# Will this change to a Trainium2 kernel pass its check?

The kernel runs 3 model parts in a row (falcon3, mt5d, qwen306) on the 8 cores of one Trainium2 chip. It is written with Tile and Bass and kept as a source tree under src/, which a build step joins into one file. The check builds it, runs it in the instruction-level simulator with the race detector on, and compares the outputs with a reference. The source before the change passes.

## The change

~~~diff
--- a/src/falcon3/wo.py
+++ b/src/falcon3/wo.py
@@ -47,5 +47,5 @@
 def send_squares(k):
     k.x.gather(k.f.ssq_all[:], k.f.ssq[:], "R p f -> S (R p) f")
 def send_residual(k):
-    k.x.scatter(k.f.x1_own[:], k.f.x1b[:], "R p S f -> S p R f", block=True)
+    k.x.scatter(k.f.x1_own[:], k.f.x1b[:], "R p S f -> S p R f")
 
--- a/src/mt5d/plan.py
+++ b/src/mt5d/plan.py
@@ -1,21 +1,21 @@
 from src.common.arena import BF16, F32
-from src.common.stages import F_ATT, F_DOWN, F_DOWN2, F_FFN, F_FFN2, F_FRONT, M_CO, M_CROSS, M_FFN, M_MID, M_OUT, M_QKV, M_SELF, Q_ATT, Q_QKV
+from src.common.stages import F_DOWN2, F_FFN, F_FFN2, M_CO, M_CROSS, M_FFN, M_MID, M_OUT, M_QKV, M_SELF, Q_ATT, Q_QKV
 class Plan:
     def __init__(self, a):
         self.w_in = {}
         D = a.region("D")
-        self.mem = D.take("m_mem", [128, 2, 768], BF16, (F_FRONT, F_ATT))
-        self.memT = D.take("m_memT", [128, 6, 160], BF16, (F_FRONT, F_ATT))
-        self.wck = D.take("m_wck", [128, 6, 384], BF16, (F_FRONT, F_ATT))
-        self.wcv = D.take("m_wcv", [128, 6, 384], BF16, (F_FRONT, F_ATT))
+        self.mem = D.take("m_mem", [128, 2, 768], BF16, (F_FFN, M_QKV))
+        self.memT = D.take("m_memT", [128, 6, 160], BF16, (F_FFN, M_QKV))
+        self.wck = D.take("m_wck", [128, 6, 384], BF16, (F_FFN, M_QKV))
+        self.wcv = D.take("m_wcv", [128, 6, 384], BF16, (F_FFN, M_QKV))
         X = a.region("X")
-        self.ck = X.take("m_ck", [128, 3, 160], BF16, (F_ATT, F_DOWN))
-        self.cv = X.take("m_cv", [128, 384], BF16, (F_ATT, F_DOWN))
-        self.cv2 = X.take("m_cv2", [32, 384], BF16, (F_ATT, F_DOWN))
-        D = a.region("D")
-        self.ck_all = D.take("m_ck_all", [128, 8, 480], BF16, (F_FFN, M_CROSS))
-        self.cv_all = D.take("m_cv_all", [128, 8, 384], BF16, (F_FFN, M_CROSS))
-        self.cv_tail = D.take("m_cv_tail", [128, 768], BF16, (F_FFN, M_CROSS))
+        self.ck = X.take("m_ck", [128, 3, 160], BF16, (M_QKV, M_SELF))
+        self.cv = X.take("m_cv", [128, 384], BF16, (M_QKV, M_SELF))
+        self.cv2 = X.take("m_cv2", [32, 384], BF16, (M_QKV, M_SELF))
+        C = a.region("C")
+        self.ck_all = C.take("m_ck_all", [128, 8, 480], BF16, (M_SELF, M_CROSS))
+        self.cv_all = C.take("m_cv_all", [128, 8, 384], BF16, (M_SELF, M_CROSS))
+        self.cv_tail = C.take("m_cv_tail", [128, 768], BF16, (M_SELF, M_CROSS))
         A = a.region("A")
         for n, last in (("wq", M_QKV), ("wk", M_QKV), ("wv", M_QKV), ("wo", M_MID), ("wcq", M_MID)):
             setattr(self, n, A.take("m_" + n, [128, 6, 768], BF16, (F_FFN, last)))
--- a/src/mt5d/qkv.py
+++ b/src/mt5d/qkv.py
@@ -40,7 +40,7 @@
     p = k.m
     k.x.gather(p.k_all[:], p.k[:].rearrange("p i n -> p (i n)"), "R p f -> S p R f")
     for u in range(2):
-        k.x.gather(p.v_all[u][:], p.v[12 * u:12 * u + 12, :], "R p f -> S (R p) f")
+        k.x.gather(p.v_all[u][:], p.v[12 * u:12 * u + 12, :], "R p f -> S (R p) f", block=u == 1)
 def query(k, name, bank, factor=None, sums=None):
     p = k.m
     w = getattr(p, name)
--- a/src/qwen306/plan.py
+++ b/src/qwen306/plan.py
@@ -6,12 +6,12 @@
         B = a.region("B1")
         self.v_past = B.take("q_v_past", [128, 16, 4, 128], BF16, (F_FFN2 + 1, Q_ATT))
         self.k_rows = B.take("q_k_rows", [128, 16, 4, 128], BF16, (F_FFN2 + 1, Q_QKV))
-        C = a.region("C")
-        self.kT = C.take("q_kT", [128, 16, 512], BF16, (M_SELF, Q_ATT))
-        self.gate = C.take("q_gate", [128, 8, 384], BF16, (M_SELF, Q_FFN))
-        self.up = C.take("q_up", [128, 8, 384], BF16, (M_SELF, Q_FFN))
-        self.sum1 = C.take("q_sum1", [128, 8, 128], BF16, (M_CO, Q_OUT))
-        self.sum2 = C.take("q_sum2", [128, 8, 128], BF16, (M_CO, Q_OUT))
+        self.kT = a.region("C", 16).take("q_kT", [128, 16, 512], BF16, (M_SELF, Q_ATT))
+        D = a.region("D")
+        self.gate = D.take("q_gate", [128, 8, 384], BF16, (M_SELF, Q_FFN))
+        self.up = D.take("q_up", [128, 8, 384], BF16, (M_SELF, Q_FFN))
+        self.sum1 = a.region("X").take("q_sum1", [128, 8, 128], BF16, (M_CO, Q_OUT))
+        self.sum2 = a.region("B0", 29.5).take("q_sum2", [128, 8, 128], BF16, (M_CO, Q_OUT))
         A = a.region("A")
         late = (M_SELF, Q_OUT)
         self.wq = A.take("q_wq", [128, 8, 256], BF16, late)
--- a/src/schedule.py
+++ b/src/schedule.py
@@ -23,8 +23,7 @@
         k.c.load_core(k)
         load.qkv(k)
         load.wo(k)
-        m_load.memory(k)
-        load.gate_up(k, 0, "gate")
+        load.gate_up(k, 0)
         k.c.make_rest(k)
         front.run(k, attention.start)
         front.own_x(k)
@@ -36,12 +35,7 @@
         attention.second(k)
     attention.send(k, 1)
     with Section(k):
-        memory.turn(k)
-        warm(k, 4, 4)
-        memory.project(k)
-        k.w.hold(warm(k, 4, 1))
-        load.gate_up(k, 0, "up")
-        warm(k, 4, 9)
+        warm(k, 4, 14)
     for t in range(2):
         with Section(k):
             wo.run(k, t)
@@ -61,6 +55,7 @@
             load.gate_up(k, group)
         load.down(k)
         m_load.first(k, "kvq")
+        m_load.memory(k)
         m_load.second(k)
         ffn.finish(k, lambda: tables(k, SILU))
         down.first(k)
@@ -87,7 +82,9 @@
     memory.send(k)
     with Section(k):
         qkv.query(k, "wq", 4, factor)
-        warm(k, 7, 10)
+        memory.turn(k)
+        warm(k, 1, 2)
+        memory.project(k)
     with Section(k):
         m_attention.run(k)
         out.add_to_x(k, "wo", 7)
~~~

## Review

The change moves the mt5d memory projection later, relocates tiles in regions C, D, X and B0, and changes two block flags. This read of src/schedule.py asks in which order sections, sends and loads are issued before the change.

~~~text
$ cat -n src/schedule.py | sed -n '1,80p'
1	from src.common.consts import Consts
2	from src.common.exchange import Exchange
3	from src.common.kernel import Kernel
4	from src.common.lines import Section
5	from src.common.norms import Columns
6	from src.common.warm import warm
7	from src.falcon3 import attention, down, ffn, front, load, plan, reduce, wo
8	from src.mt5d import attention as m_attention, cross, ffn as m_ffn, load as m_load, memory, out, plan as m_plan, qkv, reduce as m_reduce
9	from src.qwen306 import attention as q_attention, cache, ffn as q_ffn, load as q_load, plan as q_plan, qkv as q_qkv
10	LN_EXP, SILU, GELU = "natural_log_exp_and_others", "silu_and_others", "gelu_apprx_tanh_and_others"
11	def tables(k, name):
12	    k.act.preload_act_table_set(name)
13	def falcon3(k):
14	    p = k.f
15	    with Section(k):
16	        tables(k, LN_EXP)
17	        k.rank = k.pe.partition_id()
18	        load.x(k)
19	        k.c.make(k)
20	        load.gain(k)
21	        load.turn_rows(k)
22	        k.c.load(k)
23	        k.c.load_core(k)
24	        load.qkv(k)
25	        load.wo(k)
26	        m_load.memory(k)
27	        load.gate_up(k, 0, "gate")
28	        k.c.make_rest(k)
29	        front.run(k, attention.start)
30	        front.own_x(k)
31	        warm(k, 7, 2)
32	        attention.first(k)
33	        k.section.uses("PVAG", *k.c.all)
34	    attention.send(k, 0)
35	    with Section(k):
36	        attention.second(k)
37	    attention.send(k, 1)
38	    with Section(k):
39	        memory.turn(k)
40	        warm(k, 4, 4)
41	        memory.project(k)
42	        k.w.hold(warm(k, 4, 1))
43	        load.gate_up(k, 0, "up")
44	        warm(k, 4, 9)
45	    for t in range(2):
46	        with Section(k):
47	            wo.run(k, t)
48	        wo.send(k, t)
49	    with Section(k):
50	        wo.squares(k)
51	        wo.residual(k)
52	        k.w.hold(warm(k, 4, 23))
53	        load.gate_up(k, 1)
54	    wo.send_squares(k)
55	    wo.send_residual(k)
56	    with Section(k):
57	        ffn.start(k, 0)
58	    with Section(k):
59	        ffn.start(k, 1)
60	        for group in (2, 3):
61	            load.gate_up(k, group)
62	        load.down(k)
63	        m_load.first(k, "kvq")
64	        m_load.second(k)
65	        ffn.finish(k, lambda: tables(k, SILU))
66	        down.first(k)
67	        down.product(k, (4, 5))
68	    down.send(k, 0)
69	def mt5d(k):
70	    p = k.m
71	    with Section(k):
72	        down.product(k, range(6, 13))
73	        k.w.hold(k.f.tile_in[9])
74	        m_load.third(k)
75	        q_load.keys(k, 0, 2)
76	    with Section(k):
77	        tables(k, LN_EXP)
78	        qkv.begin(k, reduce.add_up(k, 0, 4, k.V))
79	        qkv.mask(k)
80	        down.product(k, (13,))
~~~

The read showed falcon3 order: memory.turn and memory.project ran after attention.send, and gate_up group 0 was split into gate and up loads. This read asks what order mt5d and qwen306 sections follow after line 80.

~~~text
$ cat -n src/schedule.py | sed -n '76,155p'
76	    with Section(k):
77	        tables(k, LN_EXP)
78	        qkv.begin(k, reduce.add_up(k, 0, 4, k.V))
79	        qkv.mask(k)
80	        down.product(k, (13,))
81	        factor = p.norm.factors(k.bank[5], p.small[0:32, 15:16])
82	        down.product(k, (14, 15))
83	        k.section.uses("VA", p.small)
84	    with Section(k):
85	        qkv.keys_values(k, factor)
86	    qkv.send(k)
87	    memory.send(k)
88	    with Section(k):
89	        qkv.query(k, "wq", 4, factor)
90	        warm(k, 7, 10)
91	    with Section(k):
92	        m_attention.run(k)
93	        out.add_to_x(k, "wo", 7)
94	        p.norm.begin(p.x[:], "mt5d_g_c", p.x_in, p.h)
95	        warm(k, 2, 3)
96	        qkv.query(k, "wcq", 1, sums=0)
97	        k.G.wait(p.q_in)
98	    down.send(k, 1)
99	    memory.tail(k)
100	    with Section(k):
101	        q_load.keys(k, 2, 8)
102	        q_load.front(k)
103	        cross.run(k)
104	        out.add_to_x(k, "wco", 1)
105	        p.norm.begin(p.x[:], "mt5d_g_m", p.x_in)
106	        p.norm.scaled(k.bank[2], p.hn[:], (3, 3))
107	        k.section.uses("V", p.hn)
108	    k.x.gather(p.h_all[:], p.hn[:].rearrange("p i n -> p (i n)"), "R p f -> S p R f")
109	    with Section(k):
110	        tables(k, GELU)
111	        reduce.add_up(k, 1, 4, k.A)
112	    with Section(k):
113	        k.w.hold_for(p.h_all)
114	        q_load.values(k, 0, 5)
115	        m_ffn.run(k)
116	    m_ffn.send(k)
117	def qwen306(k):
118	    p = k.q
119	    with Section(k):
120	        tables(k, LN_EXP)
121	        k.pool.memset(p.qrow[:], 0.0)
122	        k.pool.memset(p.sum2[:], 0.0)
123	        p.zeroed = k.G.up(k.pool.memset(p.qpad[:], 0.0))
124	        warm(k, 5, 2)
125	        k.turner.run(k, 16, (0, 1, 2, 3, 7))
126	        reduce.rows(k, (4, 6))
127	        k.section.uses("G", p.qpad, p.qrow, p.sum2)
128	    reduce.send(k)
129	    with Section(k):
130	        k.w.hold_sent(k.m.next)
131	        q_load.values(k, 5, 8)
132	        q_load.rest(k)
133	        q_qkv.take_x(k, 4)
134	        warm(k, 7, 4)
135	        q_qkv.turn(k, *q_qkv.project(k, 5))
136	        warm(k, 7, 5)
137	        full, s2 = q_attention.scores(k)
138	        done = q_attention.rows(k, full, s2)
139	        warm(k, 5, 7)
140	        q_attention.mixed(k, done)
141	        q_ffn.parts(k, p.wo, p.mix, 2, 2, p.part[0], p.mix_in, p.w_in["wo"])
142	    q_ffn.send(k, p.sum1, p.part[0])
143	    k.is_first = k.sp.partition_id() == 0
144	    reduce.store(k)
145	    with Section(k):
146	        m_reduce.run(k, (3, 4))
147	        warm(k, 7, 4)
148	    m_reduce.send(k)
149	    with Section(k):
150	        p.x_in = q_ffn.total(k, p.sum1, 5, p.x)
151	        p.norm.begin(p.x[:], "qwen306_g_m", p.x_in, p.h)
152	        warm(k, 7, 3)
153	        hid = q_ffn.hidden(k, 6, 0, lambda: tables(k, SILU))
154	        q_ffn.parts(k, p.down, p.hid, 3, 2, p.part[1], hid, p.w_in["down"])
155	        warm(k, 7, 12)
~~~

The first read left the exchange helper unopened. This read of src/common/exchange.py asks what gather, scatter and the block argument do with semaphores.

~~~text
$ cat -n src/common/exchange.py | sed -n '1,80p'
1	from concourse import mybir
2	from concourse.libnrt import ArmIdentity, get_dma_mask_from_physical
3	ARMS = 128
4	def core_of(arm, rank):
5	    first = int(arm) - int(arm) % 8
6	    chip = [ArmIdentity(first + q, n=ARMS) for q in range(8)]
7	    return next(a.pa for a in chip if a.logical % 8 == rank)
8	def route(arm, source, target):
9	    return get_dma_mask_from_physical(core_of(arm, source).phys, core_of(arm, target).phys)
10	class Exchange:
11	    def __init__(self, k, sems, shared):
12	        self.tc = k.tc
13	        self.block = k.tc.collective(replica_groups=[list(range(8))], sems=sems, shared_outs=shared)
14	        self.cc = self.block.__enter__()
15	        self.free = list(self.cc.sems)
16	    def send(self, dst, src, block, **pattern):
17	        sem = self.free.pop(0)
18	        inc = self.cc.remote_dma_broadcast_einops(dst, src, remote_sem=sem, **pattern)
19	        self.cc.wait_inc(sem, inc, acquire=[dst], block_collective=block)
20	    def gather(self, dst, src, pattern, block=False):
21	        self.send(dst, src, block, repeat=pattern)
22	    def scatter(self, dst, src, pattern, block=False):
23	        self.send(dst, src, block, rearrange=pattern)
24	    def to_first(self, dst, slot, src):
25	        sem = self.free.pop(0)
26	        for arm in self.tc.SwitchCoreId([mybir.EngineType.Pool], n=ARMS):
27	            rank, target = arm.logical % 8, core_of(arm, 0)
28	            self.cc.remote_dma(slot(rank), src, remote_sem=sem, pid=target.pnc, routing_id=target.rid,
29	                               dma_engine_mask=route(arm, rank, 0))
30	            if rank == 0:
31	                self.cc.wait_inc(sem, sum(route(arm, r, 0).bit_count() for r in range(8)), acquire=[dst])
32	    def close(self):
33	        self.block.__exit__(None, None, None)
~~~

The diff moves memory.turn and memory.project behind memory.send; both stay ahead of memory.tail. This read of src/mt5d/memory.py asks which engines, banks and tiles each of them uses.

~~~text
$ cat -n src/mt5d/memory.py | sed -n '1,80p'
1	from src.common.arena import BF16
2	from src.common.tokens import pairs
3	def turn(k):
4	    p, c = k.m, k.c
5	    p.memT_in = []
6	    k.P.wait(*p.w_in["mem"])
7	    for t, n, bank, line, copy in ((0, 128, 7, k.V, k.dve.tensor_copy), (1, 32, 6, k.A, k.act.copy)):
8	        b = k.bank[bank].bitcast(BF16)
9	        for j in range(6):
10	            full = k.pe.transpose(b[:, n * j:n * j + n], p.mem[0:n, t, pairs(j)], c.ident[0:n, 0:n])
11	        line.wait(k.P.up(full))
12	        p.memT_in.append(line.up(copy(p.memT[:, :, 128 * t:128 * t + n], b[:, 0:6 * n].rearrange("p (j n) -> p j n", j=6))))
13	    k.section.uses("P", p.mem, p.memT, c.ident)
14	    k.section.uses("VA", k.bank[6], k.bank[7])
15	def project(k):
16	    p = k.m
17	    k.P.wait(*p.memT_in, *p.w_in["wck"], *p.w_in["wcv"])
18	    b = k.bank[6]
19	    for m in range(3):
20	        for j in range(6):
21	            mm = k.pe.matmul(b[:, 160 * m:160 * m + 160], p.wck[:, j, 128 * m:128 * m + 128], p.memT[:, j, :],
22	                             start=m == 0 and j == 0, stop=j == 5, skip_group_check=True)
23	    p.keys_done = k.P.up(mm)
24	    k.V.wait(p.keys_done)
25	    k.V.up(k.dve.tensor_copy(p.ck[:], b[:, 0:480].rearrange("p (m n) -> p m n", m=3)))
26	    for t, n, dst, bank in ((0, 128, p.cv, 7), (1, 32, p.cv2, 5)):
27	        b = k.bank[bank]
28	        for j in range(6):
29	            mm = k.pe.matmul(b[0:n, 0:384], p.memT[:, j, 128 * t:128 * t + n], p.wcv[:, j, :], start=j == 0, stop=j == 5)
30	        k.A.wait(k.P.up(mm))
31	        k.A.up(k.act.copy(dst[:], b[0:n, 0:384]))
32	    k.section.uses("P", p.wck, p.wcv, p.memT)
33	    k.section.uses("VA", p.ck, p.cv, p.cv2, k.bank[5], k.bank[6], k.bank[7])
34	def send(k):
35	    p = k.m
36	    k.x.gather(p.ck_all[:], p.ck[:].rearrange("p m n -> p (m n)"), "R p f -> S p R f")
37	    k.x.gather(p.cv_all[:], p.cv[:], "R p f -> S p R f")
38	    k.x.gather(k.tail_all[:, :], p.cv2[:], "R p f -> S (R p) f")
39	def tail(k):
40	    p = k.m
41	    k.sp.dma_start(out=p.cv_tail[:].rearrange("p (a f) -> p a f", a=2), in_=k.tail_all[:, :].rearrange("(a p) f -> p a f", a=2))
42	def keys(k, h, lo, hi):
43	    m, i = h // 2, h % 2
44	    a, j = m // 3, m % 3
45	    return k.m.ck_all[64 * i:64 * i + 64, 4 * a:4 * a + 4, 160 * j + lo:160 * j + hi]
46	def values(k, h, tile):
47	    if tile == 4:
48	        return k.m.cv_tail[:, 64 * h:64 * h + 64]
49	    return k.m.cv_all[:, 4 * (h // 6) + tile, 64 * (h % 6):64 * (h % 6) + 64]
~~~

The block flag moved from send_residual to the value gather in qkv.send. This read of src/mt5d/qkv.py asks which banks, engines and tiles the query, keys_values and send functions use.

~~~text
$ cat -n src/mt5d/qkv.py | sed -n '1,70p'
1	from src.common.kernel import ACT, ALU
2	from src.common.products import columns, plain
3	def begin(k, y0):
4	    p = k.m
5	    src = k.f.y0T[:, 0:6, :]
6	    p.norm.begin(src, "mt5d_g_a", y0, p.h)
7	    k.G.wait(y0)
8	    p.x_in = k.G.up(k.pool.tensor_copy(p.x[:], src))
9	    k.section.uses("AVG", k.f.y0T, p.x)
10	def mask(k):
11	    c = k.c
12	    k.dve.tensor_scalar(k.m.mask[:], c.key_at[:], c.core[:, 0:1], -1.0e30, ALU.is_gt, ALU.mult)
13	    k.section.uses("V", k.m.mask, c.key_at, c.core)
14	def factored(k, out, bank, full, factor):
15	    n = out.shape[2]
16	    k.V.wait(full, factor)
17	    b = k.bank[bank][:, 0:192].rearrange("p (i n) -> p i n", i=6)[:, :, 0:n]
18	    return k.V.up(k.dve.tensor_tensor(out, b, k.m.r[:, 0:n].unsqueeze(1).to_broadcast([128, 6, n]), ALU.mult))
19	def keys_values(k, factor):
20	    p = k.m
21	    k.P.wait(p.norm.ready, *p.w_in["wk"])
22	    keys = factored(k, p.k[:], 6, columns(k, k.bank[6], p.wk, p.h, 6, 6, 32, plain), factor)
23	    col = p.small[0:32, 15:16]
24	    for bank, lo, hi in ((7, 0, 512), (5, 512, 768)):
25	        b = k.bank[bank]
26	        k.P.wait(*p.w_in["wv"])
27	        for j in range(6):
28	            mm = k.pe.matmul(b[0:32, 0:hi - lo], p.h[:, j, :], p.wv[:, j, lo:hi], start=j == 0, stop=j == 5)
29	        full = k.P.up(mm)
30	        if bank == 7:
31	            k.V.wait(full, factor)
32	            k.V.up(k.dve.tensor_scalar(p.v[:, lo:hi], b[0:32, 0:hi - lo], col, None, ALU.mult))
33	        else:
34	            k.A.wait(full, factor)
35	            k.A.up(k.act.activation(p.v[:, lo:hi], b[0:32, 0:hi - lo], ACT.Copy, scale=col))
36	    k.section.uses("P", p.h, p.wk, p.wv)
37	    k.section.finish(keys, p.k)
38	    k.section.uses("VA", p.v, p.small, p.r, k.bank[5], k.bank[6], k.bank[7])
39	def send(k):
40	    p = k.m
41	    k.x.gather(p.k_all[:], p.k[:].rearrange("p i n -> p (i n)"), "R p f -> S p R f")
42	    for u in range(2):
43	        k.x.gather(p.v_all[u][:], p.v[12 * u:12 * u + 12, :], "R p f -> S (R p) f")
44	def query(k, name, bank, factor=None, sums=None):
45	    p = k.m
46	    w = getattr(p, name)
47	    if sums is not None:
48	        factor = p.norm.factors(k.bank[sums])
49	    k.P.wait(p.norm.ready, *p.w_in[name])
50	    p.q_in = factored(k, p.q[:], bank, columns(k, k.bank[bank], w, p.h, 6, 6, 32, plain), factor)
51	    k.section.uses("P", w, p.h)
52	    k.section.uses("V", p.q, p.r, k.bank[bank])
~~~

ck, cv and cv2 are gathered by memory.send at memory.py lines 34-38, and the diff leaves that call ahead of turn and project; ck_all and cv_all, the targets of two of its gathers, move from D to C. This read asks which tiles the rest of src/schedule.py lists as shared outputs.

~~~text
$ cat -n src/schedule.py | sed -n '155,200p'
155	        warm(k, 7, 12)
156	    k.x.to_first(p.sum2[:], lambda r: p.sum2[:, r, :], p.part[1][:])
157	    with Section(k):
158	        y2 = q_ffn.total(k, p.sum2, 3, p.y2T)
159	        q_ffn.rows(k, y2, (5, 6))
160	    m_reduce.store(k)
161	    q_ffn.store(k)
162	def run(tc, ins, outs):
163	    k = Kernel(tc, ins, outs)
164	    k.c = Consts(k)
165	    k.f, k.m, k.q = plan.Plan(k.arena), m_plan.Plan(k.arena), q_plan.Plan(k.arena)
166	    f, m, q = k.f, k.m, k.q
167	    m.norm = Columns(k, 6, 32, 768, m.sq, m.hg, m.r)
168	    q.norm = Columns(k, 8, 16, 1024, q.sq, q.hg, q.r)
169	    k.turner = cache.Turner(k)
170	    into = (*f.mix_all, *f.x1_all, f.ssq_all, f.x1_own, *f.part_in, m.k_all, *m.v_all, m.ck_all, m.cv_all, m.h_all, m.part_in, m.next_in, q.sum1, q.sum2)
171	    k.x = Exchange(k, 22, [t[:] for t in into] + [t[:, :] for t in (k.y0_all, k.y1_all, k.tail_all)])
172	    with tc.manual_schedule():
173	        falcon3(k)
174	        mt5d(k)
175	        qwen306(k)
176	    k.x.close()
~~~

The schedule shows memory.send before turn and project in the changed order, so the gather may read ck before any write. This grep asks whether the library refuses or reports a read of unwritten or foreign SBUF.

~~~text
$ grep -rnE 'never written|uninitiali|unwritten|read before|not been written|stale' lib/concourse
(library or docs, not printed)
~~~

The unwritten-read grep pointed to check_uninitialized_reads at timeline_sim.py line 176. This grep asks what the interpreter does at such a read by a DMA.

~~~text
$ grep -rnE 'ninitialized|require_finite|require_nnan|mark_unwritten|poison' lib/concourse/bass_interp.py
(library or docs, not printed)
~~~

This grep asks where the library takes block_collective, since the block flag moved.

~~~text
$ grep -rnE 'REBASE|(RING|ring)_[A-Za-z_]*(CAP|cap|DESC|desc|SIZE|size)[A-Za-z_]*\b.*=|block_collective.*:' lib/concourse
(library or docs, not printed)
~~~

This grep over src asks whether another tile of region X is written before memory.send, which would give ck's bytes a writer.

~~~text
$ grep -rnE 'region\("(X|D|C|B0)"|\.slab|"X"' src
src/qwen306/plan.py:9:        C = a.region("C")
src/common/arena.py:3:REGIONS = {"K": 7, "A": 48, "B0": 32, "B1": 32, "C": 32, "D": 15, "E": 18, "S": 21, "X": 2.5}
src/common/arena.py:15:        self.slab = nc.alloc_sbuf_tensor("slab", [128, self.total], mybir.dt.uint8)
src/mt5d/plan.py:6:        D = a.region("D")
src/mt5d/plan.py:11:        X = a.region("X")
src/mt5d/plan.py:15:        D = a.region("D")
src/mt5d/plan.py:22:        B = a.region("B0")
src/falcon3/plan.py:13:        B = a.region("B0"), a.region("B1")
src/falcon3/plan.py:15:        self.down = a.region("C").take("f_down", [128, 8, 2048], BF16, (F_FRONT, M_QKV))
~~~

Region X holds nothing but ck, cv and cv2 before the gather, and the library grep pointed to tile.py lines 656-778. This read asks what block_collective means there.

~~~text
$ cat -n lib/concourse/tile.py | sed -n '715,794p'
(library or docs, not printed)
~~~

tile.py lines 745-752 showed that a wait with block_collective=True holds later sends of the same collective until its semaphore reaches the count, so the v_all wait likely orders peers' f_down reads before ck_all sends. This grep asks how the simulator reports an unwritten read by a DMA.

~~~text
$ grep -rnE 'ninitiali[sz]ed|unwritten|nnan|poison' lib/concourse/bass_interp_rust.pyi
(library or docs, not printed)
~~~

bass_interp_rust.pyi lines 453-465 showed that the uninitialized-read check is on by default and raises on unwritten bytes or another tensor's. The question now is what the check of the changed kernel reports for the gather of m_ck issued before project.

## Verdict

1. The change moves turn and project into the query section, but memory.send keeps its place directly ahead of that section.
2. Before: schedule.py lines 38-41 ran project, whose copies write ck, cv and cv2 (memory.py lines 25 and 31), long before line 87 sent them.
3. Now: that send gathers the three sources (memory.py lines 36-38) while nothing has written them.
4. The grep of regions in the source before the change shows X opened in mt5d/plan.py line 11 only, and the change adds q_sum1 there, live from M_CO; its first writer is project. With check_uninitialized_reads on, as it is by default, a read of unwritten bytes raises (bass_interp_rust.pyi lines 453-465). This risk weighs most and likely fires.
5. ck_all over f_down in C: peers' v_all arrivals follow their keys_values, traced after down.product(14, 15); the blocking wait holds the same collective's later sends until the count is reached (tile.py lines 745-752). Likely closed.
6. The outcome is a bad read of m_ck.

Forecast: bad read.

## The check

~~~text
tile_stack_falcon3_mt5d_qwen306.py: 41 modules, 1729 lines
E   concourse.bass_interp.WorkerFailure: Worker process crashed during simulation: 1 (exit code 1), 2 (exit code 1), 3 (exit code 1), 4 (exit code 1), 6 (exit code 1), 7 (exit code 1)
E   Worker 1 raised RuntimeError: Attempt to read data for sbuf tensor timed_kernel/m_ck_177 (id: 90) accessed memory that's uninitialized [len(self.mem_ids) = 184]
E   caused by RuntimeError: in instruction I-1864: OpDebugInfo(OpDebugInfoData { op_name: None, tensorizer_id: None, filename: Some("tile_stack_falcon3_mt5d_qwen306.py"), lineno: Some(273), bass_funcname: Some("common_exchange__Exchange.send"), kernel_name: Some("test_tile_stack_falcon3_mt5d_qwen306:timed_kernel"), 
E   (The other workers' errors are in this exception's `raised`, and on stderr.)
1 failed
~~~

## Finding the cause

The check answered the question: m_ck was read unwritten in Exchange.send. This read asks how the changed src/schedule.py orders memory.send, turn and project.

~~~text
$ cat -n src/schedule.py | sed -n '48,100p'
48	    wo.send_squares(k)
49	    wo.send_residual(k)
50	    with Section(k):
51	        ffn.start(k, 0)
52	    with Section(k):
53	        ffn.start(k, 1)
54	        for group in (2, 3):
55	            load.gate_up(k, group)
56	        load.down(k)
57	        m_load.first(k, "kvq")
58	        m_load.memory(k)
59	        m_load.second(k)
60	        ffn.finish(k, lambda: tables(k, SILU))
61	        down.first(k)
62	        down.product(k, (4, 5))
63	    down.send(k, 0)
64	def mt5d(k):
65	    p = k.m
66	    with Section(k):
67	        down.product(k, range(6, 13))
68	        k.w.hold(k.f.tile_in[9])
69	        m_load.third(k)
70	        q_load.keys(k, 0, 2)
71	    with Section(k):
72	        tables(k, LN_EXP)
73	        qkv.begin(k, reduce.add_up(k, 0, 4, k.V))
74	        qkv.mask(k)
75	        down.product(k, (13,))
76	        factor = p.norm.factors(k.bank[5], p.small[0:32, 15:16])
77	        down.product(k, (14, 15))
78	        k.section.uses("VA", p.small)
79	    with Section(k):
80	        qkv.keys_values(k, factor)
81	    qkv.send(k)
82	    memory.send(k)
83	    with Section(k):
84	        qkv.query(k, "wq", 4, factor)
85	        memory.turn(k)
86	        warm(k, 1, 2)
87	        memory.project(k)
88	    with Section(k):
89	        m_attention.run(k)
90	        out.add_to_x(k, "wo", 7)
91	        p.norm.begin(p.x[:], "mt5d_g_c", p.x_in, p.h)
92	        warm(k, 2, 3)
93	        qkv.query(k, "wcq", 1, sums=0)
94	        k.G.wait(p.q_in)
95	    down.send(k, 1)
96	    memory.tail(k)
97	    with Section(k):
98	        q_load.keys(k, 2, 8)
99	        q_load.front(k)
100	        cross.run(k)
~~~

This read of src/mt5d/attention.py asks which banks and tiles run after the query section.

~~~text
$ cat -n src/mt5d/attention.py | sed -n '1,60p'
1	from src.common import softmax
2	from src.common.arena import BF16
3	from src.common.kernel import ALU, X
4	from src.common.warm import warm
5	from src.mt5d.config import SCALE
6	def scores(k, g):
7	    p = k.m
8	    b = k.bank[g]
9	    k.P.wait(p.q_in)
10	    for i in range(4):
11	        h = 4 * g + i
12	        half = slice(64 * (h % 2), 64 * (h % 2) + 64)
13	        keys = p.k_all[half, :, 24 * (h // 2):24 * (h // 2) + 24]
14	        mm = k.pe.matmul(b[32 * i:32 * i + 32, 0:192].rearrange("p (r n) -> p r n", r=8), p.q[half, h // 2, :], keys, start=True, stop=True)
15	    return k.P.up(mm)
16	def masked(k, g, full):
17	    p = k.m
18	    split = "p (r u n) -> p r u n"
19	    k.V.wait(full)
20	    k.V.wait(k.V.up(k.dve.tensor_tensor(p.s[g][:].rearrange("p (u r n) -> p r u n", u=2, r=8), k.bank[g][:, 0:192].rearrange(split, r=8, u=2),
21	                                        p.mask[:].rearrange(split, r=8, u=2), ALU.add)))
22	    m, r = p.small[:, 2 * g:2 * g + 1], p.small[:, 2 * g + 1:2 * g + 2]
23	    ready = softmax.shift(k, m, SCALE, k.V.up(k.dve.reduce_max(m, p.s[g][:], X)))
24	    return softmax.exps(k, p.p[g][:], p.s[g][:], m, SCALE, r, ready)
25	def turned(k, g, rows):
26	    p = k.m
27	    b = k.bank[3 + g].bitcast(BF16)
28	    k.P.wait(rows)
29	    for u in range(2):
30	        full = k.pe.transpose(b[0:96, 128 * u:128 * u + 128], p.p[g][:, 96 * u:96 * u + 96], k.c.ident[:])
31	    line, copy = (k.V, k.dve.tensor_copy) if g == 1 else (k.A, k.act.copy)
32	    line.wait(k.P.up(full))
33	    return line.up(copy(p.pT[g][:], b[0:96, 0:256].rearrange("p (u n) -> p u n", u=2)))
34	def run(k):
35	    p = k.m
36	    full = [scores(k, g) for g in range(3)]
37	    exps = [masked(k, g, full[g]) for g in range(3)]
38	    rows = [softmax.divide(k, p.p[g][:], p.small[:, 2 * g + 1:2 * g + 2], exps[g]) for g in range(3)]
39	    warm(k, 7, 7)
40	    turns = [turned(k, g, rows[g]) for g in range(3)]
41	    b = k.bank[6]
42	    for h in range(12):
43	        g, i = h // 4, h % 4
44	        k.P.wait(turns[g])
45	        out = b[64 * (h % 2):64 * (h % 2) + 64, 32 * (h // 2):32 * (h // 2) + 32]
46	        for u in range(2):
47	            mm = k.pe.matmul(out, p.v_all[u][:, 64 * h:64 * h + 64], p.pT[g][:, u, 32 * i:32 * i + 32], start=u == 0, stop=u == 1, skip_group_check=True)
48	    k.V.wait(k.P.up(mm))
49	    p.mix_in = k.V.up(k.dve.tensor_copy(p.mix[:], b[:, 0:192].rearrange("p (i n) -> p i n", i=6)))
50	    k.section.uses("P", p.q, p.k_all, *p.v_all, *p.p, *p.pT, p.mix, k.c.ident)
51	    k.section.uses("VA", *p.s, p.mask, p.small, *k.bank[0:7])
~~~

This read of src/common/stream.py asks how k.w.load and hold order a load against earlier readers.

~~~text
$ cat -n src/common/stream.py | sed -n '1,70p'
1	from src.common.lines import Counter
2	DEPTH = 4
3	class Stream:
4	    def __init__(self, k):
5	        self.k, self.line = k, k.S
6	        self.slots = [Counter(k, f"w{i}") for i in range(DEPTH)]
7	        self.depth, self.marks = DEPTH, []
8	    def load(self, tensor, dst, src):
9	        slot = self.slots[len(self.marks) % DEPTH]
10	        self.line.wait((slot, slot.n))
11	        if len(self.marks) >= self.depth:
12	            self.line.wait(self.marks[-self.depth])
13	        mark = slot.up(self.line.eng.dma_start(out=dst, in_=src), 16)
14	        self.marks.append(mark)
15	        self.k.section.finish(mark, tensor)
16	        return mark
17	    def hold(self, *marks):
18	        self.line.wait(*marks)
19	    def hold_sent(self, tensor):
20	        sp = self.line.eng
21	        sp.clobber_nop([sp.lower_ap(tensor[:])])
22	        self.k.section.uses("P", tensor)
23	    def hold_for(self, *tensors):
24	        sp = self.line.eng
25	        sp.keepalive_nop([sp.lower_ap(t[:]) for t in tensors])
26	        self.k.section.uses("P", *tensors)
27	class Batch:
28	    def __init__(self, k, name, engine):
29	        self.k, self.count, self.tensors, self.engine = k, Counter(k, name), {}, engine
30	    def load(self, tensor, dst, src):
31	        self.count.up(self.engine.dma_start(out=dst, in_=src), 16)
32	        self.tensors[id(tensor)] = tensor
33	    def close(self):
34	        mark = (self.count, self.count.n)
35	        self.k.section.finish(mark, *self.tensors.values())
36	        return mark
~~~

This read of src/mt5d/cross.py asks where ck_all, cv_all and cv_tail are used and what marks it waits for.

~~~text
$ cat -n src/mt5d/cross.py | sed -n '1,60p'
1	from src.common import softmax
2	from src.common.arena import BF16
3	from src.common.kernel import X
4	from src.common.warm import warm
5	from src.mt5d import memory
6	from src.mt5d.config import SCALE
7	def scores(k, g):
8	    p = k.m
9	    b = (k.bank[2 * g], k.bank[2 * g + 1])
10	    k.P.wait(p.q_in)
11	    for i in range(4):
12	        h = 4 * g + i
13	        half = slice(64 * (h % 2), 64 * (h % 2) + 64)
14	        for u, n in ((0, 128), (1, 32)):
15	            out = b[u][32 * i:32 * i + 32, 0:4 * n].rearrange("p (r n) -> p r n", r=4)
16	            mm = k.pe.matmul(out, p.q[half, h // 2, :], memory.keys(k, h, 128 * u, 128 * u + n), start=True, stop=True)
17	    return k.P.up(mm)
18	def exps(k, g, full):
19	    p = k.m
20	    b = (k.bank[2 * g], k.bank[2 * g + 1])
21	    m, r, m2, r2 = (p.small[:, 4 * g + i:4 * g + i + 1] for i in range(4))
22	    k.V.wait(full)
23	    k.dve.reduce_max(m, b[0][:], X)
24	    ready = softmax.shift(k, m, SCALE, k.V.up(k.dve.reduce_max(m2, b[1][:, 0:128], X)), m2)
25	    softmax.exps(k, p.cp[g][:, 0:512], b[0][:], m, SCALE, r, ready)
26	    return softmax.exps(k, p.cp[g][:, 512:640], b[1][:, 0:128], m, SCALE, r2, ready)
27	def turned(k, g, rows, free):
28	    p = k.m
29	    b = k.bank[6 + g % 2].bitcast(BF16)
30	    k.P.wait(rows, free)
31	    for t in range(5):
32	        full = k.pe.transpose(b[:, 128 * t:128 * t + 128], p.cp[g][:, 128 * t:128 * t + 128], k.c.ident[:])
33	    k.V.wait(k.P.up(full))
34	    return k.V.up(k.dve.tensor_copy(p.cpT[g][:], b[:, 0:640].rearrange("p (t n) -> p t n", t=5)))
35	def run(k):
36	    p = k.m
37	    full = [scores(k, g) for g in range(3)]
38	    exp = [exps(k, g, full[g]) for g in range(3)]
39	    rows = [softmax.divide(k, p.cp[g][:], p.small[:, 4 * g + 1:4 * g + 2], exp[g], p.small[:, 4 * g + 3:4 * g + 4], k.A if g == 1 else None)
40	            for g in range(3)]
41	    warm(k, 7, 8)
42	    turns = []
43	    for g in range(3):
44	        turns.append(turned(k, g, rows[g], turns[0] if g == 2 else None))
45	    b = k.bank[0]
46	    k.P.wait(exp[0])
47	    for h in range(12):
48	        g, i = h // 4, h % 4
49	        k.P.wait(turns[g])
50	        out = b[64 * (h % 2):64 * (h % 2) + 64, 32 * (h // 2):32 * (h // 2) + 32]
51	        for t in range(5):
52	            mm = k.pe.matmul(out, memory.values(k, h, t), p.cpT[g][:, t, 32 * i:32 * i + 32], start=t == 0, stop=t == 4, skip_group_check=True)
53	    k.A.wait(k.P.up(mm))
54	    p.mix_in = k.A.up(k.act.copy(p.mix[:], b[:, 0:192].rearrange("p (i n) -> p i n", i=6)))
55	    k.section.uses("P", p.q, p.ck_all, p.cv_all, p.cv_tail, *p.cp, *p.cpT, p.mix, k.c.ident)
56	    k.section.uses("VA", p.small, *k.bank)
~~~

The reads showed memory.send at schedule.py line 82 ahead of turn and project at lines 85 and 87, and cross.py lines 16 and 52 as the readers of ck_all, cv_all and cv_tail, in cross.run, called at line 100. The question is whether sending behind the query section cures the read.

The check names m_ck_177, read while uninitialized by an instruction of Exchange.send. Line 82 of src/schedule.py calls memory.send, which gathers ck, cv and cv2 (src/mt5d/memory.py lines 36-38). Their writers are the copies of project (memory.py lines 25 and 31), now called at schedule.py line 87, in the section behind the send. Region X has no earlier tile, so the sources hold no written byte. The change moved turn and project from the falcon3 part, ahead of every send of the keys, into the query section and left memory.send where it was. The send therefore found no earlier writer to wait for. The send belongs behind the section that ends at line 87 and ahead of memory.tail at line 96 and cross.run at line 100.

~~~diff
--- a/src/schedule.py
+++ b/src/schedule.py
@@ -79,12 +79,12 @@
     with Section(k):
         qkv.keys_values(k, factor)
     qkv.send(k)
-    memory.send(k)
     with Section(k):
         qkv.query(k, "wq", 4, factor)
         memory.turn(k)
         warm(k, 1, 2)
         memory.project(k)
+    memory.send(k)
     with Section(k):
         m_attention.run(k)
         out.add_to_x(k, "wo", 7)
~~~

The gathers of ck, cv and cv2 should wait for project's copies, and the uninitialized read should disappear. The kernel likely passes. The removed block on the x1_own scatter and the reload of region D were not traced to the end and remain the likely places for another failure.

~~~text
tile_stack_falcon3_mt5d_qwen306.py: 41 modules, 1729 lines
Relative error of output 0 in the simulator: 4.502e-03
Relative error of output 1 in the simulator: 7.207e-03
Relative error of output 2 in the simulator: 7.343e-03
1 passed
~~~

The fix was run again with one part left out at a time (lines of the changed kernel):
- src/schedule.py:82: needed; without it: E   IndexError: pop from empty list
- src/schedule.py:88: needed; without it: E   concourse.bass_interp.WorkerFailure: Worker process crashed during simulation: 2 (exit code 1), 3 (exit code 1), 5 (exit code 1), 6 (exit code 1), 7 (exit code 1), 8 (exit code 1)

## Why

The change moved memory.turn and memory.project from the falcon3 part of src/schedule.py into the query section of mt5d, but left memory.send (line 82 of the changed file) ahead of that section. memory.send gathers ck, cv and cv2 (src/mt5d/memory.py lines 36-38), which project writes at lines 25 and 31. The check stopped in Exchange.send on m_ck, reported as uninitialized. Moving memory.send behind the query section, with nothing else altered, made the kernel pass, so the runs isolate its position as the cause. They do not separate the three gathers: the printed error names m_ck alone.

In these runs the changed kernel failed with memory.send traced ahead of project, and it held with memory.send traced behind project, as in the source before the change.

Read before the verdict: src/schedule.py:1-80, src/schedule.py:76-155, src/common/exchange.py:1-80, src/mt5d/memory.py:1-80, src/mt5d/qkv.py:1-70, src/schedule.py:155-200, lib/concourse/tile.py:715-794.
